# Will this change to a Trainium2 kernel pass its check?

The kernel runs 3 model parts in a row (persimmon, moonl, qwen317) on the 8 cores of one Trainium2 chip. It is written with Tile and Bass and kept as a source tree under src/, which a build step joins into one file. The check builds it, runs it in the instruction-level simulator with the race detector on, and compares the outputs with a reference. The source before the change passes.

## The change

~~~diff
--- a/src/common/job.py
+++ b/src/common/job.py
@@ -13,7 +13,7 @@
         self.early, self.late = tc.alloc_semaphore("section_open"), tc.alloc_semaphore("section_result")
         self.stream = Stream(self, depth=12)
         self.exchange = Exchange(self)
-        self.rank, self.rank_on_act = self.sp.partition_id(), self.act.partition_id()
+        self.rank = self.sp.partition_id()
         self.done, self.results, self.sends = None, [], 0
     @contextmanager
     def section(self):
--- a/src/persimmon/norm_in.py
+++ b/src/persimmon/norm_in.py
@@ -1,47 +1,52 @@
 from concourse import mybir
 from src.common.flip import flip_rows
 from src.common.norms import layer_stats, part_stats
-from src.common.order import hold
+from src.common.order import Ring, Slot, hold
 from src.persimmon.config import BLOCKS, EPS
 Op, Act = mybir.AluOpType, mybir.ActivationFunctionType
-ROWS = 48
-ON_ACT = (2, 5, 8, 11, 14)
-def columns(job):
+ON_ACT = (2, 3, 4, 5)
+def columns(job, landed):
     m = job.mem
     job.touch(m.norm_cols16, m.norm_cols)
-    hold(job.dve, *job.norm_cols_marks)
+    hold(job.dve, landed)
     job.norm_cols_ready = job.V.tick(job.dve.tensor_copy(m.norm_cols[:], m.norm_cols16[:]))
-def norm_half(job, half, arrived):
-    m, dve = job.mem, job.dve
-    x, out = getattr(m, f"rows{half}"), getattr(m, f"normed{half}")
-    job.touch(x, out, m.room)
-    hold(dve, *arrived)
-    parts = [(i, x[:, 512 * i : 512 * i + 512]) for i in range(4)]
-    last = part_stats(job, parts, m.room[:ROWS, :])
-    mean, scale, ready = layer_stats(job, last, EPS, m.room[:ROWS, :])
-    hold(dve, ready)
-    return job.V.tick(dve.tensor_scalar(out[:], x[:], mean, scale, Op.subtract, Op.mult))
-def flip_half(job, half, normed, banks):
-    m = job.mem
-    src, out = getattr(m, f"normed{half}"), getattr(m, f"firstT{half}")
-    job.touch(src, m.norm_cols)
-    hold(job.dve, job.norm_cols_ready)
-    hold(job.act, job.norm_cols_ready)
-    block = lambda k: src[:].rearrange("p (c k) -> p k c", k=BLOCKS)[:, k, :]
-    gain, bias = (lambda k: m.norm_cols[:, 0, k : k + 1]), (lambda k: m.norm_cols[:, 1, k : k + 1])
-    marks, _ = flip_rows(job, block, ROWS, BLOCKS, banks, out, gain, bias, (normed, job.tables_ready))
-    job.result([out], marks)
-def arrange(job, half):
-    m, marks = job.mem, []
-    src = getattr(m, f"first{half}")
-    job.touch(m.hT)
-    for k in range(BLOCKS):
-        dst = m.hT[:, k, 384 * half : 384 * half + 384].rearrange("p (t r i) -> p r t i", t=3, r=8)
-        part = src[:, :, k, :].rearrange("p r (t i) -> p r t i", i=16)
-        if k in ON_ACT:
-            marks.append(job.A.tick(job.act.activation(dst, part, Act.Copy)))
+class Entry:
+    def __init__(self, job):
+        m = job.mem
+        self.job, self.rooms, self.rows = job, Ring([Slot(m.room), Slot(m.room2)]), Ring([Slot(m.normed0), Slot(m.normed1)])
+        self.tile, self.flipped = {}, {}
+    def stats(self, t):
+        job, room, x = self.job, self.rooms.next(), getattr(self.job.mem, f"input{t}")
+        job.touch(room.t, x)
+        hold(job.dve, job.x_marks[t], room.free)
+        self.tile[t] = x, room, part_stats(job, [(i, x[:, 512 * i : 512 * i + 512]) for i in range(4)], room.t[:])
+    def root(self, t):
+        x, room, last = self.tile[t]
+        self.tile[t] = x, room, layer_stats(self.job, last, EPS, room.t[:])
+    def norm(self, t):
+        job, act, dve = self.job, self.job.act, self.job.dve
+        (x, room, (mean, scale, ready)), rows = self.tile[t], self.rows.next()
+        job.touch(rows.t)
+        if t in ON_ACT:
+            shift = room.t[:, 28:29]
+            hold(dve, ready)
+            shifted = job.V.tick(dve.tensor_scalar(shift, mean, scale, -1.0, Op.mult, Op.mult))
+            hold(act, shifted, rows.free)
+            room.free = job.A.tick(act.activation(rows.t[:], x[:], Act.Identity, bias=shift, scale=scale))
         else:
-            marks.append(job.V.tick(job.dve.tensor_copy(dst, part)))
-    job.result([src], [marks[-1], marks[-2]])
-    return marks
+            hold(dve, ready, rows.free)
+            room.free = job.V.tick(dve.tensor_scalar(rows.t[:], x[:], mean, scale, Op.subtract, Op.mult))
+        self.tile[t] = rows, room.free
+    def flip(self, t, banks):
+        job, m, (rows, normed) = self.job, self.job.mem, self.tile[t]
+        job.touch(m.norm_cols, m.hT, rows.t)
+        if t == 0:
+            hold(job.dve, job.norm_cols_ready)
+            hold(job.act, job.norm_cols_ready)
+        blocks = rows.t[:].rearrange("p (c k) -> p k c", k=BLOCKS)
+        out = m.hT[:, :, 128 * t : 128 * t + 128]
+        gain, bias = (lambda k: m.norm_cols[:, 0, k : k + 1]), (lambda k: m.norm_cols[:, 1, k : k + 1])
+        marks, rows.free = flip_rows(job, lambda k: blocks[:, k, :], 128, BLOCKS, banks, out, gain, bias, (normed, job.tables_ready))
+        self.flipped[t] = [marks[0]] * (BLOCKS // 2) + [marks[1]] * (BLOCKS // 2)
+        return rows.free
 
--- a/src/persimmon/opening.py
+++ b/src/persimmon/opening.py
@@ -7,47 +7,36 @@
 class Opening:
     def __init__(self, job):
         m = self.mem = job.mem
-        self.job = job
-        job.touch(m.rows0, m.rows1)
-        batches = [Batch(job, engine, f"own_rows{half}") for half, engine in enumerate((job.sp, job.act))]
-        for j in range(3):
-            for half, batch in enumerate(batches):
-                plan.load_own_rows(job, half, j, batch)
-        self.own = [[b.landed()] for b in batches]
-        plan.load_norm_columns(job)
-        job.wqkv_marks = [[], []]
+        self.job, job.x_marks, job.wqkv_marks = job, [], [[], []]
+        plan.load_tile(job, 0)
         plan.load_projections(job, 0)
+        plan.load_tile(job, 1)
         plan.load_projections(job, 1)
+        for t in range(2, 6):
+            plan.load_tile(job, t)
         tables.load(job)
-        self.rows, self.angles = Batch(job, job.act, "rows_landed"), Batch(job, job.act, "angles_landed")
+        columns, self.rows, self.angles = (Batch(job, job.act, f"{n}_landed") for n in ("columns", "rows", "angles"))
+        plan.load_norm_columns(job, columns)
         plan.load_rows(job, self.rows, self.angles)
+        plan.load_own_rows(job)
+        plan.load_weights(job)
         job.act.preload_act_table_set("natural_log_exp_and_others")
         norms.constants(job)
+        tables.cast(job)
+        norm_in.columns(job, columns.landed())
         job.v_marks, job.qkT_marks = [None] * 6, [None] * 6
         clear(job)
-        self.rotation, self.sets, self.full, self.flipped = Rotation(job), {}, {}, {}
-    def norm(self, half):
-        job, m = self.job, self.mem
-        normed = norm_in.norm_half(job, half, self.own[half])
-        if not half:
-            tables.cast(job)
-            norm_in.columns(job)
-        norm_in.flip_half(job, half, normed, m.banks[4:6] if half else m.banks[6:8])
+        self.entry, self.rotation, self.sets, self.full = norm_in.Entry(job), Rotation(job), {}, {}
     def spread(self, vectors):
         tables.vectors(self.job, vectors)
         spread_rows(self.job, self.rows.landed(), self.angles.landed(), self.mem.banks[6:8])
         turn_tables(self.job)
-    def arrange(self, half):
-        marks = norm_in.arrange(self.job, half)
-        if half:
-            plan.load_weights(self.job, marks[-2:])
-        self.flipped.update(dict.fromkeys(range(3 * half, 3 * half + 3), marks))
     def banks(self, t):
         return (self.mem.banks[t], self.mem.banks[3 + t]) if t < 3 else (self.mem.banks[1], self.mem.banks[3])
-    def all(self, t):
-        self.full[t] = project(self.job, t, self.flipped[t], *self.banks(t))
+    def part(self, t, blocks):
+        self.full[t] = project(self.job, t, self.entry.flipped[t], *self.banks(t), blocks)
     def quarter(self, t, i):
-        self.full[t] = project(self.job, t, self.flipped[t], *self.banks(t), range(4 * i, 4 * i + 4))
+        self.part(t, range(4 * i, 4 * i + 4))
     def begin(self, t):
         self.sets[t] = self.rotation.begin(t, self.full[t], *self.banks(t))
     def measure(self, t):
@@ -56,22 +45,42 @@
         self.rotation.finish(self.sets[t])
     def flip(self, t, bank):
         self.rotation.flip(t, self.sets[t], self.mem.banks[bank])
+    def enter(self, t):
+        return self.entry.flip(t, self.mem.banks[6:8])
+    def ready(self, t):
+        self.entry.root(t)
+        self.entry.norm(t)
+        if t < 5:
+            self.entry.stats(t + 1)
+    def around(self, t):
+        self.part(t, range(0, 8))
+        self.enter(t + 1)
+        self.part(t, range(8, 16))
     def projections(self, vectors):
-        self.arrange(0)
-        self.all(0)
+        self.entry.stats(0)
+        self.ready(0)
+        self.enter(0)
+        self.ready(1)
+        self.around(0)
         self.spread(vectors)
+        self.ready(2)
         self.begin(0)
-        self.all(1)
-        self.arrange(1)
+        self.around(1)
+        self.ready(3)
         self.measure(0)
         self.begin(1)
         self.finish(0)
-        self.all(2)
+        self.around(2)
+        self.ready(4)
         self.measure(1)
         self.begin(2)
         self.finish(1)
         self.flip(0, 7)
         tables.columns(self.job, self.mem.banks[6])
+        self.enter(4)
+        self.ready(5)
+    def last_tile(self):
+        plan.load_down(self.job, [self.enter(5)])
     def close(self):
         plan.load_bias_rows(self.job, [self.sets[5].summed, self.sets[5].ready])
         plan.load_base(self.job, [self.full[5]])
--- a/src/persimmon/plan.py
+++ b/src/persimmon/plan.py
@@ -10,8 +10,8 @@
 VECTORS = [f"persimmon_{n}" for n in ("g_m", "b_m", "b_up")]
 def place(mem):
     put = mem.place
-    put("first0", (128, 8, 16, 48), BF16, 0, (0, 0))
-    put("first1", (128, 8, 16, 48), BF16, 12288, (0, 0))
+    for t in range(6):
+        put(f"input{t}", (128, 2048), BF16, 4096 * t, (0, 0))
     put("gathered0", (128, 8, 16, 32), BF16, 24576, (1, 4))
     put("gathered1", (128, 8, 16, 16), BF16, 32768, (1, 4))
     put("gathered2", (128, 8, 16, 48), BF16, 36864, (1, 4))
@@ -21,7 +21,7 @@
     put("wqkv", (128, 3, 16, 256), BF16, 49152, (0, 0))
     put("wup", (128, 16, 1024), BF16, 73728, (0, 4))
     put("wdn0", (128, 2, 2048), BF16, 106496, (3, 6))
-    put("wdn1", (128, 6, 2048), BF16, 114688, (0, 6))
+    put("wdn1", (128, 6, 2048), BF16, 114688, (0.5, 6))
     put("qz", (128, 4, 768), BF16, 106496, (0, 2))
     put("wo", (128, 2, 2048), BF16, 139264, (0, 2))
     put("kT", (128, 2, 768), BF16, 147456, (1, 2))
@@ -42,8 +42,8 @@
     put("norm_cols16", (128, 2, 16), BF16, 179968, (0, 0))
     put("norm_cols", (128, 2, 16), F32, 180032, (0, 0))
     put("qkv_bias", (128, 768), BF16, 195072, (0.5, 0.5))
-    put("normed0", (48, 2048), BF16, 147456, (0, 0))
-    put("normed1", (48, 2048), BF16, 173056, (0, 0))
+    put("normed0", (128, 2048), BF16, 131072, (0, 0))
+    put("normed1", (128, 2048), BF16, 135168, (0, 0))
     put("table32", (128, 608), F32, 181248, (0, 0))
     put("vec_rows", (128, 128), BF16, 186048, (0, 0))
     put("base0", (49, 2048), BF16, 49152, (1, 2))
@@ -54,8 +54,6 @@
     attend.place(mem, "p_", 173056, (1, 2))
     for i in range(3):
         put(f"send{i}", (128, 2048), BF16, 181248 + 4096 * i, (1, 10))
-    put("firstT0", (128, 16, 48), BF16, 193536, (0, 0))
-    put("firstT1", (128, 16, 48), BF16, 195072, (0, 0))
     put("flipped0", (128, 16, 32), BF16, 193536, (1, 4))
     put("flipped1", (128, 16, 16), BF16, 194560, (1, 4))
     put("flipped2", (128, 16, 48), BF16, 195072, (1, 4))
@@ -70,11 +68,15 @@
     put("room", (128, 32), F32, 210528, (0, 11))
     put("room2", (128, 32), F32, 210656, (0, 11))
     put("eps", (128, 2), F32, 210784, (0, 11))
-def load_norm_columns(job):
+def load_tile(job, t):
+    x = getattr(job.mem, f"input{t}")
+    job.touch(x)
+    job.x_marks.append(job.stream.load(x[:], job.ins["persimmon_x"][128 * t : 128 * t + 128, :]))
+def load_norm_columns(job, batch):
     m, ins = job.mem, job.ins
     job.touch(m.norm_cols16)
-    cols = ((j, ins[f"persimmon_{n}"].rearrange("(p k) -> p k", k=16)) for j, n in enumerate(("g_a", "b_a")))
-    job.norm_cols_marks = [job.stream.load(m.norm_cols16[:, j, :], src) for j, src in cols]
+    for j, n in enumerate(("g_a", "b_a")):
+        batch.load(m.norm_cols16[:, j, :], ins[f"persimmon_{n}"].rearrange("(p k) -> p k", k=16))
 def load_projections(job, part):
     m, ks = job.mem, slice(8 * part, 8 * part + 8)
     job.touch(m.wqkv)
@@ -90,23 +92,31 @@
         at += src.shape[1]
     for j, n in enumerate(("cos", "sin")):
         angles.load(m.angles[:, j], ins[f"persimmon_{n}"].rearrange("(t p) c -> p t c", p=128))
-def load_weights(job, after):
+def load_weights(job):
     m, ins, load = job.mem, job.ins, job.stream.load
-    job.touch(m.wo, m.wup, m.wdn1)
+    job.touch(m.wo, m.wup)
     wo = ins["persimmon_w_o"].rearrange("(k p) c -> p k c", p=128)
-    job.wo_marks = [load(m.wo[:, k, :], wo[:, k, :], after) for k in range(2)]
+    job.wo_marks = [load(m.wo[:, k, :], wo[:, k, :]) for k in range(2)]
     wup = ins["persimmon_w_up"].rearrange("(k p) c -> p k c", p=128)
     job.wup_marks = [load(m.wup[:, 4 * k : 4 * k + 4, :], wup[:, 4 * k : 4 * k + 4, :]) for k in range(4)]
-    wdn = ins["persimmon_w_down"].rearrange("(k p) c -> p k c", p=128)
-    job.wdn_marks = [load(m.wdn1[:, 2 * k - 2 : 2 * k, :], wdn[:, 2 * k : 2 * k + 2, :]) for k in range(1, 4)]
+def load_down(job, after):
+    m = job.mem
+    job.touch(m.wdn1)
+    wdn = job.ins["persimmon_w_down"].rearrange("(k p) c -> p k c", p=128)
+    parts = ((m.wdn1[:, 2 * k - 2 : 2 * k, :], wdn[:, 2 * k : 2 * k + 2, :]) for k in range(1, 4))
+    job.wdn_marks = [job.stream.load(dst, src, after) for dst, src in parts]
 def load_down_rest(job, after):
     job.touch(job.mem.wdn0)
     wdn = job.ins["persimmon_w_down"].rearrange("(k p) c -> p k c", p=128)
     job.wdn_marks.append(job.stream.load(job.mem.wdn0[:], wdn[:, :2, :], after))
-def load_own_rows(job, half, j, batch):
-    rows, first = getattr(job.mem, f"rows{half}"), job.rank if batch.engine is job.sp else job.rank_on_act
-    row = first * 16 + 128 * (3 * half + j)
-    batch.load(rows[16 * j : 16 * j + 16, :], job.ins["persimmon_x"][bass.ds(row, 16), :])
+def load_own_rows(job):
+    m = job.mem
+    job.touch(m.rows0, m.rows1)
+    job.own_marks = [[], []]
+    for t in range(6):
+        rows, j = getattr(m, f"rows{t // 3}"), t % 3
+        src = job.ins["persimmon_x"][bass.ds(job.rank * 16 + 128 * t, 16), :]
+        job.own_marks[t // 3].append(job.stream.load(rows[16 * j : 16 * j + 16, :], src))
 def load_base(job, after):
     m, ins = job.mem, job.ins
     job.touch(m.base0)
--- a/src/persimmon/program.py
+++ b/src/persimmon/program.py
@@ -3,27 +3,22 @@
 from src.persimmon import attention, middle, mlp
 from src.persimmon.opening import Opening
 def opening(job, vectors):
-    m, x, waiting = job.mem, job.exchange, []
+    waiting = []
     def step():
         done = next(steps)
         if done:
             job.result([done[1]], done[2])
             waiting.append(done[:2])
-    with x.block([m.first0[:], m.first1[:]], sends=2):
-        with job.section():
-            first = Opening(job)
-            first.norm(0)
-        x.gather(m.first0[:], m.firstT0[:])
-        with job.section():
-            first.norm(1)
-        x.gather(m.first1[:], m.firstT1[:])
     with job.section():
+        first = Opening(job)
         first.projections(vectors)
         steps = attention.begin(job).tiles(range(6), job.send_rows)
         advance(steps, 2)
         for t in (3, 4, 5):
             for i in range(4):
                 first.quarter(t, i)
+                if (t, i) == (3, 0):
+                    first.last_tile()
                 step()
                 if i == 0:
                     first.flip(t - 2, 7)
@@ -40,9 +35,9 @@
         step()
         first.flip(5, 7)
         first.close()
-    return first.own, steps, waiting
-def attention_and_up(job, own, steps, waiting, begun, raised):
-    m, x = job.mem, job.exchange
+    return steps, waiting
+def attention_and_up(job, steps, waiting, begun, raised):
+    m, x, own = job.mem, job.exchange, job.own_marks
     received = m.numbered("recv", range(6))
     def sums(group, n, bank):
         return middle.sum_rows(job, group, own[0], Ring([m.banks[bank]]), range(n, n + 1), True)
~~~

## Review

In place() of src/persimmon/plan.py the diff adds input0 to input5, moves normed0 and normed1 to new offsets, and lets the lifetime of wdn1 start at 0.5. Which other tensors in place() lie on bytes 0 to 24576, 106496 to 139264 and 147456 onwards, and in which phases do they live?

~~~text
$ cat -n src/persimmon/plan.py | sed -n '1,80p'
1	import concourse.bass as bass
2	from src.common import attend
3	from src.common.arena import BF16, F32
4	EIGHT = ("core_a", "core_b", "hbm")
5	SHARDS = {
6	    **{f"persimmon_w_{n}": (None, EIGHT) for n in ("q", "k", "v", "up")},
7	    **{f"persimmon_b_{n}": (EIGHT,) for n in ("q", "k", "v", "up")},
8	    **{f"persimmon_w_{n}": (EIGHT, None) for n in ("o", "down")},
9	}
10	VECTORS = [f"persimmon_{n}" for n in ("g_m", "b_m", "b_up")]
11	def place(mem):
12	    put = mem.place
13	    put("first0", (128, 8, 16, 48), BF16, 0, (0, 0))
14	    put("first1", (128, 8, 16, 48), BF16, 12288, (0, 0))
15	    put("gathered0", (128, 8, 16, 32), BF16, 24576, (1, 4))
16	    put("gathered1", (128, 8, 16, 16), BF16, 32768, (1, 4))
17	    put("gathered2", (128, 8, 16, 48), BF16, 36864, (1, 4))
18	    put("hT", (128, 16, 768), BF16, 24576, (0, 0))
19	    for i in range(6):
20	        put(f"recv{i}", (128, 2048), BF16, 4096 * i, (1, 11))
21	    put("wqkv", (128, 3, 16, 256), BF16, 49152, (0, 0))
22	    put("wup", (128, 16, 1024), BF16, 73728, (0, 4))
23	    put("wdn0", (128, 2, 2048), BF16, 106496, (3, 6))
24	    put("wdn1", (128, 6, 2048), BF16, 114688, (0, 6))
25	    put("qz", (128, 4, 768), BF16, 106496, (0, 2))
26	    put("wo", (128, 2, 2048), BF16, 139264, (0, 2))
27	    put("kT", (128, 2, 768), BF16, 147456, (1, 2))
28	    put("v", (128, 6, 256), BF16, 153600, (0, 2))
29	    put("hidT", (128, 8, 6, 128), BF16, 139264, (3, 6))
30	    for i in range(2):
31	        put(f"qk{i}", (128, 8, 64), F32, 156672 + 2048 * i, (0, 0))
32	        put(f"turned{i}", (128, 8, 64), F32, 160768 + 2048 * i, (0, 0))
33	        put(f"squares{i}", (128, 8, 64), F32, 164864 + 2048 * i, (0, 0))
34	        put(f"crossed{i}", (128, 8, 32), F32, 168960 + 1024 * i, (0, 0))
35	        put(f"qkr{i}", (128, 512), BF16, 171008 + 1024 * i, (0, 0))
36	        put(f"qk_sums{i}", (128, 16), F32, 180288 + 64 * i, (0, 1))
37	    put("turn_a", (128, 6, 2, 64), F32, 206432, (0.5, 0.5))
38	    put("turn_b", (128, 6, 2, 32), F32, 193536, (0.5, 0.5))
39	    put("angles", (128, 2, 6, 16), BF16, 177792, (0, 0))
40	    put("head_gain", (128, 2, 64), F32, 183744, (0, 0))
41	    put("small_rows", (1, 896), BF16, 184256, (0, 0))
42	    put("norm_cols16", (128, 2, 16), BF16, 179968, (0, 0))
43	    put("norm_cols", (128, 2, 16), F32, 180032, (0, 0))
44	    put("qkv_bias", (128, 768), BF16, 195072, (0.5, 0.5))
45	    put("normed0", (48, 2048), BF16, 147456, (0, 0))
46	    put("normed1", (48, 2048), BF16, 173056, (0, 0))
47	    put("table32", (128, 608), F32, 181248, (0, 0))
48	    put("vec_rows", (128, 128), BF16, 186048, (0, 0))
49	    put("base0", (49, 2048), BF16, 49152, (1, 2))
50	    put("res0", (48, 2048), F32, 156672, (1, 5))
51	    put("res1", (48, 2048), F32, 164864, (1, 7))
52	    for i in range(2):
53	        put(f"relu{i}", (128, 384), F32, 151552 + 1536 * i, (3, 4))
54	    attend.place(mem, "p_", 173056, (1, 2))
55	    for i in range(3):
56	        put(f"send{i}", (128, 2048), BF16, 181248 + 4096 * i, (1, 10))
57	    put("firstT0", (128, 16, 48), BF16, 193536, (0, 0))
58	    put("firstT1", (128, 16, 48), BF16, 195072, (0, 0))
59	    put("flipped0", (128, 16, 32), BF16, 193536, (1, 4))
60	    put("flipped1", (128, 16, 16), BF16, 194560, (1, 4))
61	    put("flipped2", (128, 16, 48), BF16, 195072, (1, 4))
62	    put("rows0", (48, 2048), BF16, 196608, (0, 11))
63	    put("rows1", (48, 2048), BF16, 200704, (0, 11))
64	    for t, at in enumerate((98304, 102400, 173056, 177152, 24576, 28672)):
65	        put(f"page{t}", (128, 2048), BF16, at, (9, 9) if t < 2 else (10, 10))
66	    put("table16", (128, 608), BF16, 204800, (0, 11))
67	    put("vec_cols", (128, 128), F32, 212032, (0, 11))
68	    put("bias_rows", (33, 2048), BF16, 206432, (1, 7))
69	    put("ones", (33, 128), BF16, 211776, (0, 7))
70	    put("room", (128, 32), F32, 210528, (0, 11))
71	    put("room2", (128, 32), F32, 210656, (0, 11))
72	    put("eps", (128, 2), F32, 210784, (0, 11))
73	def load_norm_columns(job):
74	    m, ins = job.mem, job.ins
75	    job.touch(m.norm_cols16)
76	    cols = ((j, ins[f"persimmon_{n}"].rearrange("(p k) -> p k", k=16)) for j, n in enumerate(("g_a", "b_a")))
77	    job.norm_cols_marks = [job.stream.load(m.norm_cols16[:, j, :], src) for j, src in cols]
78	def load_projections(job, part):
79	    m, ks = job.mem, slice(8 * part, 8 * part + 8)
80	    job.touch(m.wqkv)
~~~

Lines 13 to 72 show wdn1 from 114688 for 6 times 4096 bytes, ending at 139264; its last two blocks would lie on the new normed0 and normed1. Among the remaining hazards are the lost wait on rows, the new column 28 of room from the diff, the shared Entry rings, PSUM banks, semaphores and queue order. Which columns of room do part_stats and layer_stats of src/common/norms.py, imported in the diff, use?

~~~text
$ cat -n src/common/norms.py | sed -n '1,70p'
1	from concourse import mybir
2	from src.common.order import hold
3	Act = mybir.ActivationFunctionType
4	EPS = {1e-5: 0, 1e-6: 1}
5	def constants(job):
6	    job.touch(job.mem.eps)
7	    for eps, at in EPS.items():
8	        job.eps_ready = job.V.tick(job.dve.memset(job.mem.eps[:, at : at + 1], eps))
9	def inverse_root(job, out, src, scale, eps, ready, first=0):
10	    act, A = job.act, job.A
11	    job.touch(job.mem.eps)
12	    hold(act, ready, job.eps_ready)
13	    bias = job.mem.eps[first : first + out.shape[0], EPS[eps] : EPS[eps] + 1]
14	    last = A.tick(act.activation(out, src, Act.Ln, bias=bias, scale=scale))
15	    hold(act, last)
16	    return A.tick(act.activation(out, out, Act.Exp, scale=-0.5))
17	def part_stats(job, parts, room):
18	    for i, part in parts:
19	        last = job.V.tick(job.dve.bn_stats(room[:, 6 * i : 6 * i + 6], part))
20	    return last
21	def layer_stats(job, last, eps, room, first=0):
22	    dve, V = job.dve, job.V
23	    hold(dve, last)
24	    last = V.tick(dve.bn_aggr(room[:, 24:26], room[:, :24]))
25	    return room[:, 24:25], room[:, 26:27], inverse_root(job, room[:, 26:27], room[:, 25:26], 1.0, eps, last, first)
~~~

The same lines of place() put wdn1 over both new normed tiles, so the return value of Entry.flip guards the weight load. Where are flip_rows, Ring, Slot, hold, Batch and Stream defined, so that both sides of the waits can be read?

~~~text
$ grep -rnE 'def |^class ' src/common
src/common/flip.py:4:def flip_rows(job, block, rows, blocks, banks, out, gain, bias=None, wait=(), keep=slice(None)):
src/common/products.py:4:def partial_sums(job, banks, rows, blocks, weights, chunks, out, wait=(), tokens=128):
src/common/warm.py:2:def keep(job, bank, n):
src/common/arena.py:7:class Bank:
src/common/arena.py:8:    def __init__(self, pair, half):
src/common/arena.py:13:class Arena:
src/common/arena.py:14:    def __init__(self, nc):
src/common/arena.py:19:    def place(self, name, shape, dtype, at, phases):
src/common/arena.py:30:    def __getattr__(self, name):
src/common/arena.py:32:    def numbered(self, name, numbers):
src/common/arena.py:34:    def ring(self, *numbers):
src/common/stream.py:2:class Stream:
src/common/stream.py:3:    def __init__(self, job, depth):
src/common/stream.py:6:    def load(self, dst, src, after=()):
src/common/stream.py:14:class Batch:
src/common/stream.py:15:    def __init__(self, job, engine, name):
src/common/stream.py:17:    def load(self, dst, src):
src/common/stream.py:20:    def landed(self):
src/common/tables.py:10:def load(job):
src/common/tables.py:21:def cast(job):
src/common/tables.py:28:def adder(job, tile, rows):
src/common/tables.py:31:def own(job, rows):
src/common/tables.py:33:def swap(job):
src/common/tables.py:35:def vectors(job, names):
src/common/tables.py:45:def columns(job, bank):
src/common/tables.py:52:def column(job, name, k):
src/common/order.py:2:class Mark(NamedTuple):
src/common/order.py:5:class Clock:
src/common/order.py:6:    def __init__(self, tc, name):
src/common/order.py:8:    def tick(self, inst):
src/common/order.py:12:    def last(self):
src/common/order.py:14:def hold(engine, *marks):
src/common/order.py:18:class Ring:
src/common/order.py:19:    def __init__(self, items):
src/common/order.py:21:    def next(self):
src/common/order.py:24:class Slot:
src/common/order.py:25:    def __init__(self, t):
src/common/fold.py:5:def fold(job, received, rows, chunks, banks, base, out, bias=None, first_row=0, by_act=None):
src/common/exchange.py:6:class Exchange:
src/common/exchange.py:7:    def __init__(self, job):
(71 lines in all)
~~~

norms.py lines 19 to 25 use columns 0 to 26, so column 28 of the 32 in room is free; layer_stats holds the mark of the last bn_stats. The list of definitions locates flip_rows at src/common/flip.py line 4. Which mark does flip_rows return as second value and which banks, reader engines and marks does it use?

~~~text
$ cat -n src/common/flip.py | sed -n '1,40p'
1	from concourse import mybir
2	from src.common.order import hold
3	Op, Act = mybir.AluOpType, mybir.ActivationFunctionType
4	def flip_rows(job, block, rows, blocks, banks, out, gain, bias=None, wait=(), keep=slice(None)):
5	    pe, half, marks = job.pe, (blocks + 1) // 2, []
6	    runs = lambda ap: ap.rearrange("p (j i) -> p j i", i=16)
7	    job.touch(job.mem.table16)
8	    hold(pe, *wait)
9	    for which, bank in enumerate(banks):
10	        ks = range(half) if which == 0 else range(half, blocks)
11	        job.touch(bank.pair)
12	        hold(pe, bank.free)
13	        for at, k in enumerate(ks):
14	            last = pe.transpose(bank.b16[:, rows * at : rows * at + rows], block(k), job.ident[:rows, :rows])
15	        full = job.P.tick(last)
16	        hold(job.dve if which else job.act, full)
17	        for at, k in enumerate(ks):
18	            piece, dst = runs(bank.b16[:, rows * at : rows * at + rows])[:, keep], runs(out[:, k, :])
19	            if which == 0:
20	                last = job.act.activation(dst, piece, Act.Identity, bias=bias(k) if bias else 0.0, scale=gain(k))
21	            elif bias:
22	                last = job.dve.tensor_scalar(dst, piece, gain(k), bias(k), Op.mult, Op.add)
23	            else:
24	                last = job.dve.tensor_scalar(dst, piece, gain(k), None, Op.mult)
25	        bank.free = (job.V if which else job.A).tick(last)
26	        marks.append(bank.free)
27	    return marks, full
~~~

The list of definitions named the class Arena in src/common/arena.py from line 13. How does place() turn phases into tiles and lifetimes, and what refuses or permits tiles with phases 0, 0.5 and 1 on the same bytes?

~~~text
$ cat -n src/common/arena.py | sed -n '1,50p'
1	from concourse import mybir
2	from src.common.order import Ring
3	F32, BF16 = mybir.dt.float32, mybir.dt.bfloat16
4	SIZE = {F32: 4, BF16: 2}
5	BASE = 16512
6	BYTES = 212736
7	class Bank:
8	    def __init__(self, pair, half):
9	        self.pair = pair
10	        self.f32 = pair[:, 512 * half : 512 * half + 512]
11	        self.b16 = self.f32.bitcast(BF16)
12	        self.free = None
13	class Arena:
14	    def __init__(self, nc):
15	        self.nc, self.placed, self.mem = nc, [], {}
16	        self.slab = nc.alloc_sbuf_tensor("slab", [128, BYTES], mybir.dt.uint8)
17	        self.pairs = [nc.alloc_psum_tensor(f"pair{i}", [128, 1024], F32) for i in range(4)]
18	        self.banks = [Bank(self.pairs[i // 2], i % 2) for i in range(8)]
19	    def place(self, name, shape, dtype, at, phases):
20	        size = SIZE[dtype]
21	        for n in shape[1:]:
22	            size *= n
23	        assert at % 32 == 0 and at + size <= BYTES, (name, at, size)
24	        for other, lo, hi, first, last in self.placed:
25	            apart = at >= hi or lo >= at + size or phases[0] > last or first > phases[1]
26	            assert apart, f"{name} at {at}+{size} meets {other} at {lo}..{hi}"
27	        self.placed.append((name, at, at + size, *phases))
28	        self.mem[name] = self.nc.alloc_sbuf_tensor_at(name, list(shape), dtype, offset=BASE + at)
29	        return self.mem[name]
30	    def __getattr__(self, name):
31	        return self.__dict__["mem"][name]
32	    def numbered(self, name, numbers):
33	        return [self.mem[f"{name}{i}"] for i in numbers]
34	    def ring(self, *numbers):
35	        return Ring(self.banks[i] for i in numbers)
~~~

The first hunk of the diff is in src/common/job.py. What do touch, result and section require of a tile that outlives a section, now that two sections are dropped?

~~~text
$ cat -n src/common/job.py | sed -n '1,75p'
1	from contextlib import contextmanager
2	from src.common.arena import Arena
3	from src.common.exchange import Exchange
4	from src.common.order import Clock, hold
5	from src.common.stream import Stream
6	class Job:
7	    def __init__(self, tc, ins, outs):
8	        self.tc, self.nc, self.ins, self.outs = tc, tc.nc, ins, outs
9	        nc = tc.nc
10	        self.pe, self.dve, self.act, self.pool, self.sp = nc.tensor, nc.vector, nc.scalar, nc.gpsimd, nc.sync
11	        self.P, self.V, self.A, self.G = (Clock(tc, f"{n}_count") for n in ("pe", "dve", "act", "pool"))
12	        self.mem = Arena(nc)
13	        self.early, self.late = tc.alloc_semaphore("section_open"), tc.alloc_semaphore("section_result")
14	        self.stream = Stream(self, depth=12)
15	        self.exchange = Exchange(self)
16	        self.rank, self.rank_on_act = self.sp.partition_id(), self.act.partition_id()
17	        self.done, self.results, self.sends = None, [], 0
18	    @contextmanager
19	    def section(self):
20	        self.done, self.results = {(self.early, 1): [], (self.late, 1): []}, []
21	        with self.tc.tile_critical(done=self.done):
22	            self.pe.nop().then_inc(self.early, 1)
23	            yield
24	            hold(self.pool, *self.results)
25	            self.pool.nop().then_inc(self.late, 1)
26	        self.done = None
27	    def send_rows(self):
28	        self.sends = self.sends % 3 + 1
29	        return getattr(self.mem, f"send{self.sends - 1}")
30	    def touch(self, *tensors):
31	        listed = self.done[self.early, 1]
32	        for t in tensors:
33	            if all(t.name != x.name for x in listed):
34	                listed.append(t[:])
35	    def result(self, tensors, marks):
36	        self.done[self.late, 1] += [t[:] for t in tensors]
37	        self.results += marks
~~~

Opening in src/persimmon/opening.py, printed only as hunks in the diff, uses Rotation and project. What does its helper clear look like as a whole?

~~~text
$ cat -n src/persimmon/rotate.py | sed -n '1,80p'
1	from concourse import mybir
2	from src.common.norms import inverse_root
3	from src.common.order import Ring, hold
4	from src.persimmon.config import EPS, HEAD, SCALE, TILES, TURN
5	Op, Act = mybir.AluOpType, mybir.ActivationFunctionType
6	AX = mybir.AxisListType
7	PARTS = ((slice(0, TURN), slice(TURN, 2 * TURN), -1.0), (slice(TURN, 2 * TURN), slice(0, TURN), 1.0))
8	def spread_rows(job, landed, angles_landed, banks):
9	    m, pe = job.mem, job.pe
10	    job.touch(m.ones, m.small_rows, m.qkv_bias, m.head_gain, *(b.pair for b in banks))
11	    job.ones_ready = job.V.tick(job.dve.memset(m.ones[:], 1.0))
12	    hold(pe, job.ones_ready, landed)
13	    pe.matmul(banks[0].f32, m.ones[:1, :], m.small_rows[:, :512], start=True, stop=True)
14	    full = job.P.tick(pe.matmul(banks[1].f32[:, :384], m.ones[:1, :], m.small_rows[:, 512:], start=True, stop=True))
15	    hold(job.dve, full)
16	    banks[0].free = job.V.tick(job.dve.tensor_copy(m.qkv_bias[:, :512], banks[0].f32))
17	    hold(job.act, full)
18	    job.act.activation(m.qkv_bias[:, 512:], banks[1].f32[:, :256], Act.Copy)
19	    gains = m.head_gain[:].rearrange("p j e -> p (j e)")
20	    banks[1].free = job.A.tick(job.act.activation(gains, banks[1].f32[:, 256:384], Act.Copy))
21	    job.spread_marks = [banks[0].free, banks[1].free]
22	    job.angles_landed = angles_landed
23	def tables(job):
24	    m, pool, G = job.mem, job.pool, job.G
25	    job.touch(m.turn_a, m.turn_b, m.angles, m.head_gain)
26	    hold(pool, *job.spread_marks, job.angles_landed)
27	    cos, sin = m.angles[:, 0], m.angles[:, 1]
28	    for j, scale in ((0, SCALE), (1, 1.0)):
29	        every = lambda cut: m.head_gain[:, j, cut].unsqueeze(1).broadcast_to([128, TILES, cut.stop - cut.start])
30	        rest = slice(2 * TURN, HEAD)
31	        for to, other, sign in PARTS:
32	            pool.tensor_tensor(m.turn_a[:, :, j, to], cos, every(to), Op.mult)
33	            last = G.tick(pool.tensor_tensor(m.turn_b[:, :, j, to], sin, every(other), Op.mult))
34	            hold(pool, last)
35	            last = G.tick(pool.tensor_scalar(m.turn_b[:, :, j, to], m.turn_b[:, :, j, to], sign * scale, None, Op.mult))
36	        last = G.tick(pool.tensor_copy(m.turn_a[:, :, j, rest], every(rest)))
37	        if scale != 1.0:
38	            hold(pool, last)
39	            last = G.tick(pool.tensor_scalar(m.turn_a[:, :, j, :], m.turn_a[:, :, j, :], scale, None, Op.mult))
40	    job.turn_ready = last
41	def clear(job):
42	    m = job.mem
43	    job.touch(m.qz)
44	    for half in range(2):
45	        other = slice(64 - 64 * half, 128 - 64 * half)
46	        job.q_cleared = job.G.tick(job.pool.memset(m.qz[other, half::2, :], 0.0))
47	        hold(job.pool, job.q_cleared)
48	class Scratch:
49	    def __init__(self, m, i):
50	        self.qk, self.turned, self.squares = (getattr(m, f"{n}{i}") for n in ("qk", "turned", "squares"))
51	        self.crossed, self.qkr, self.sums = (getattr(m, f"{n}{i}") for n in ("crossed", "qkr", "qk_sums"))
52	        self.squared = self.reduced = self.summed = self.flipped = self.ready = None
53	class Rotation:
54	    def __init__(self, job):
55	        self.job, self.sets = job, Ring([Scratch(job.mem, i) for i in range(2)])
56	    def begin(self, t, full, qk_bank, v_bank):
57	        job, m, s = self.job, self.job.mem, self.sets.next()
58	        dve, act, pool = job.dve, job.act, job.pool
59	        job.touch(m.qkv_bias, m.v, m.turn_a, m.turn_b, qk_bank.pair, v_bank.pair)
60	        job.touch(s.qk, s.turned, s.squares, s.crossed)
61	        hold(dve, full, s.squared, s.summed, *job.spread_marks)
62	        flat = s.qk[:].rearrange("p h e -> p (h e)")
63	        qk = qk_bank.free = job.V.tick(dve.tensor_tensor(flat, qk_bank.f32, m.qkv_bias[:, :512], Op.add))
64	        hold(act, qk, s.reduced)
65	        s.squared = job.A.tick(act.activation(s.squares[:], s.qk[:], Act.Square))
66	        v_bank.free = job.V.tick(dve.tensor_tensor(m.v[:, t, :], v_bank.f32[:, :256], m.qkv_bias[:, 512:], Op.add))
67	        job.v_marks[t] = v_bank.free
68	        four = lambda ap: ap.rearrange("p (j h) e -> p j h e", j=2)
69	        spread = lambda ap: ap.unsqueeze(2).broadcast_to([128, 2, 4, ap.shape[-1]])
70	        hold(pool, qk, job.turn_ready, s.ready)
71	        turned = job.G.tick(pool.tensor_tensor(four(s.turned[:]), four(s.qk[:]), spread(m.turn_a[:, t]), Op.mult))
72	        for to, other, _ in PARTS:
73	            crossed = four(s.crossed[:, :, to])
74	            last = job.G.tick(pool.tensor_tensor(crossed, four(s.qk[:, :, other]), spread(m.turn_b[:, t, :, to]), Op.mult))
75	        hold(pool, turned, last)
76	        both = s.turned[:, :, : 2 * TURN]
77	        s.summed = job.G.tick(pool.tensor_tensor(both, both, s.crossed[:], Op.add))
78	        return s
79	    def measure(self, s):
80	        job, dve = self.job, self.job.dve
~~~

rotate.py line 12 makes PE wait for ones_ready and landed, with no bank.free, before lines 13 and 14 write banks 6 and 7; flip.py lines 16 to 26 read the first bank on ACT, the second on DVE. The new projections() calls tables.vectors between enter(1) and spread_rows. Does tables.vectors, or the load and cast, make PE or DVE wait for ACT?

~~~text
$ cat -n src/common/tables.py | sed -n '1,60p'
1	import numpy as np
2	from src.common.arena import BF16, F32
3	from src.common.order import hold
4	from src.common.stream import Batch
5	P = 128
6	OUT_OF_SIGHT = -1e30
7	SEL = 80
8	SWAP = 2 * P + 2 * SEL + 16
9	OWN = SWAP + P
10	def load(job):
11	    table = np.zeros((P, OWN + 48), np.float32)
12	    table[:, :P] = np.eye(P)
13	    table[:, P : 2 * P] = np.where(np.arange(P)[:, None] >= np.arange(P)[None, :], 0.0, OUT_OF_SIGHT)
14	    table[np.arange(P), 2 * P + SEL + np.arange(P) % 16] = 1.0
15	    table[np.arange(P), SWAP + (np.arange(P) ^ 32)] = 1.0
16	    table[:48, OWN:], table[48, OWN:] = np.eye(48), 1.0
17	    source = job.nc.inline_tensor(table, name="tables")
18	    batch = Batch(job, job.act, "tables_landed")
19	    batch.load(job.mem.table32[:], source[:, :])
20	    job.table_landed = batch.landed()
21	def cast(job):
22	    m = job.mem
23	    job.touch(m.table32, m.table16)
24	    hold(job.dve, job.table_landed)
25	    job.tables_ready = job.V.tick(job.dve.tensor_copy(m.table16[:], m.table32[:]))
26	    job.ident = m.table16[:, :P]
27	    job.causal = m.table16[:, P : 2 * P]
28	def adder(job, tile, rows):
29	    start = 2 * P + SEL - 16 * tile
30	    return job.mem.table16[:, start : start + rows]
31	def own(job, rows):
32	    return job.mem.table16[:49, OWN : OWN + rows]
33	def swap(job):
34	    return job.mem.table16[:, SWAP : SWAP + P]
35	def vectors(job, names):
36	    m, at, first = job.mem, 0, {}
37	    job.touch(m.vec_rows)
38	    batch = Batch(job, job.act, "vectors_landed")
39	    for name in names:
40	        src = job.ins[name]
41	        n = src.shape[0] // P
42	        batch.load(m.vec_rows[at : at + n, :], src.rearrange("(n p) -> n p", p=P))
43	        first[name], at = at, at + n
44	    job.vec_first, job.vec_count, job.vec_landed = first, at, batch.landed()
45	def columns(job, bank):
46	    m, n = job.mem, job.vec_count
47	    job.touch(m.vec_rows, m.vec_cols, bank.pair)
48	    hold(job.pe, job.tables_ready, job.vec_landed, bank.free)
49	    flipped = job.P.tick(job.pe.transpose(bank.b16[:, :n], m.vec_rows[:n, :], job.ident[:n, :n]))
50	    hold(job.dve, flipped)
51	    bank.free = job.cols_ready = job.V.tick(job.dve.tensor_copy(m.vec_cols[:, :n], bank.b16[:, :n]))
52	def column(job, name, k):
53	    at = job.vec_first[name] + k
54	    return job.mem.vec_cols[:, at : at + 1]
~~~

The diff calls project(job, t, marks, bank, bank, blocks) for blocks 8 to 15 between enter(1) and spread. In which file and lines is project defined, and which marks does PE hold there?

~~~text
$ grep -rnE 'def project|hold\(pe|hold\(job\.pe' src
src/qwen317/project.py:6:def project(job, bank):
src/qwen317/project.py:9:    hold(pe, job.h3_ready, bank.free, *job.wqkv3_marks)
src/qwen317/enter.py:17:    hold(pe, job.turn3_ready)
src/qwen317/enter.py:21:        hold(pe, bank.free)
src/qwen317/enter.py:41:    hold(pe, bank.free, *copies)
src/qwen317/finish.py:22:    hold(pe, mixed, job.wo3_mark, bank.free)
src/qwen317/finish.py:34:    hold(pe, bank.free, job.turn3_ready)
src/qwen317/prepare.py:8:    hold(pe, bank.free, job.kcache_marks[pair // 2])
src/qwen317/attend.py:14:    hold(pe, job.qk3_ready, flip_bank.free)
src/qwen317/attend.py:22:    hold(pe, flip_bank.free, bank.free, *job.key_marks)
src/qwen317/attend.py:45:    hold(pe, softened, flip_bank.free)
src/qwen317/attend.py:53:    hold(pe, flip_bank.free, bank.free, *job.vcache_marks)
src/qwen317/attend.py:64:    hold(pe, ready, flip_bank.free)
src/moonl/mlp.py:16:        hold(pe, *job.wgu_marks)
src/moonl/mlp.py:21:                hold(pe, bank.free)
src/moonl/project.py:19:        hold(pe, job.widened, bank.free)
src/moonl/project.py:41:        hold(pe, bank.free)
src/moonl/project.py:56:        hold(pe, *job.wq2_marks)
src/moonl/project.py:70:        hold(pe, copied, swapped.free)
src/moonl/project.py:99:        hold(pe, job.wlift_mark, self.moved)
src/moonl/project.py:111:            hold(pe, bank.free)
src/moonl/enter.py:44:    hold(pe, *flipped, job.wkv_mark, bank.free)
src/moonl/enter.py:67:    hold(pe, ready, flip_bank.free)
src/common/flip.py:8:    hold(pe, *wait)
src/common/flip.py:12:        hold(pe, bank.free)
src/common/products.py:6:    hold(pe, *wait)
src/common/products.py:10:        hold(pe, bank.free)
src/common/warm.py:5:        hold(job.pe, job.tables_ready, bank.free)
src/common/tables.py:48:    hold(job.pe, job.tables_ready, job.vec_landed, bank.free)
src/common/fold.py:11:        hold(pe, bank.free)
src/common/attend.py:59:        hold(pe, *(b.free for b in u.banks), *self.view.score_marks(u.tile))
src/common/attend.py:87:        hold(pe, ready, u.bank.free)
src/common/attend.py:98:        hold(pe, u.bank.free, *view.value_marks(u.tile))
src/common/attend.py:100:            hold(pe, self.mix_bank.free)
src/common/attend.py:117:        hold(pe, mixed, bank.free, *view.out_marks)
src/persimmon/tail.py:9:    hold(job.pe, job.bias_row_marks[1], job.ones_ready)
src/persimmon/opening.py:59:    def projections(self, vectors):
src/persimmon/mlp.py:16:                hold(pe, job.wup_marks[k // 4])
src/persimmon/mlp.py:35:        hold(job.pe, bank.free)
src/persimmon/middle.py:22:        hold(job.pe, *job.base_marks)
(47 lines in all)
~~~

The list of definitions named Mark, Clock, hold, Ring and Slot in src/common/order.py. How does hold treat marks of value None, several marks of one clock and marks already waited for?

~~~text
$ cat -n src/common/order.py | sed -n '1,40p'
1	from typing import NamedTuple
2	class Mark(NamedTuple):
3	    sem: object
4	    n: int
5	class Clock:
6	    def __init__(self, tc, name):
7	        self.sem, self.n = tc.alloc_semaphore(name), 0
8	    def tick(self, inst):
9	        inst.then_inc(self.sem, 1)
10	        self.n += 1
11	        return Mark(self.sem, self.n)
12	    def last(self):
13	        return Mark(self.sem, self.n)
14	def hold(engine, *marks):
15	    for m in marks:
16	        if m is not None:
17	            engine.wait_ge(m.sem, m.n)
18	class Ring:
19	    def __init__(self, items):
20	        self.items, self.k = list(items), 0
21	    def next(self):
22	        self.k += 1
23	        return self.items[(self.k - 1) % len(self.items)]
24	class Slot:
25	    def __init__(self, t):
26	        self.t, self.free = t, None
~~~

The new wdn1, input and own-row loads pass through Stream, and the row, angle and column loads through Batch, both in src/common/stream.py. Which queues issue them, how many may be in flight, and can a held load block later loads or count wrongly?

~~~text
$ cat -n src/common/stream.py | sed -n '1,35p'
1	from src.common.order import Mark, hold
2	class Stream:
3	    def __init__(self, job, depth):
4	        self.job, self.depth, self.count = job, depth, 0
5	        self.sems = [job.tc.alloc_semaphore(f"load{i}") for i in range(depth)]
6	    def load(self, dst, src, after=()):
7	        sp, lap, sem = self.job.sp, self.count // self.depth, self.sems[self.count % self.depth]
8	        if lap:
9	            sp.wait_ge(sem, 16 * lap)
10	        hold(sp, *after)
11	        sp.dma_start(dst, src).then_inc(sem, 16)
12	        self.count += 1
13	        return Mark(sem, 16 * lap + 16)
14	class Batch:
15	    def __init__(self, job, engine, name):
16	        self.engine, self.sem, self.count = engine, job.tc.alloc_semaphore(name), 0
17	    def load(self, dst, src):
18	        self.engine.dma_start(dst, src).then_inc(self.sem, 16)
19	        self.count += 1
20	    def landed(self):
21	        return Mark(self.sem, 16 * self.count)
~~~

order.py lines 14 to 17 wait only for given marks; tables.vectors only issues loads on ACT; Stream waits lap by lap on sp. The 40 printed lines of 47 did not show the project of src/persimmon. Which marks does PE hold there between enter(1) and spread, and can one of them cover the ACT read of bank 6?

~~~text
$ grep -rnE 'project|hold\(.*(pe,|marks|flipped)|Ring\(|last_tile' src/persimmon
src/persimmon/norm_in.py:12:    hold(job.dve, *job.norm_cols_marks)
src/persimmon/tail.py:9:    hold(job.pe, job.bias_row_marks[1], job.ones_ready)
src/persimmon/opening.py:4:from src.persimmon.qkv import project
src/persimmon/opening.py:19:        plan.load_projections(job, 0)
src/persimmon/opening.py:20:        plan.load_projections(job, 1)
src/persimmon/opening.py:48:        self.full[t] = project(self.job, t, self.flipped[t], *self.banks(t))
src/persimmon/opening.py:50:        self.full[t] = project(self.job, t, self.flipped[t], *self.banks(t), range(4 * i, 4 * i + 4))
src/persimmon/opening.py:59:    def projections(self, vectors):
src/persimmon/mlp.py:10:        self.relus = Ring([Slot(m.relu0), Slot(m.relu1)])
src/persimmon/mlp.py:16:                hold(pe, job.wup_marks[k // 4])
src/persimmon/mlp.py:35:        hold(job.pe, bank.free)
src/persimmon/plan.py:78:def load_projections(job, part):
src/persimmon/middle.py:22:        hold(job.pe, *job.base_marks)
src/persimmon/middle.py:26:        hold(job.pe, job.bias_row_marks[0], job.ones_ready)
src/persimmon/middle.py:35:    hold(job.dve, *marks)
src/persimmon/program.py:21:        first.projections(vectors)
src/persimmon/program.py:48:        return middle.sum_rows(job, group, own[0], Ring([m.banks[bank]]), range(n, n + 1), True)
src/persimmon/rotate.py:12:    hold(pe, job.ones_ready, landed)
src/persimmon/rotate.py:26:    hold(pool, *job.spread_marks, job.angles_landed)
src/persimmon/rotate.py:55:        self.job, self.sets = job, Ring([Scratch(job.mem, i) for i in range(2)])
src/persimmon/rotate.py:61:        hold(dve, full, s.squared, s.summed, *job.spread_marks)
src/persimmon/rotate.py:89:        hold(dve, s.measured, s.summed, s.flipped)
src/persimmon/rotate.py:96:        hold(pe, s.ready, bank.free)
src/persimmon/rotate.py:100:        hold(job.act, s.flipped)
src/persimmon/qkv.py:3:def project(job, t, flipped, qk_bank, v_bank, blocks=range(BLOCKS)):
src/persimmon/qkv.py:7:        hold(pe, qk_bank.free, v_bank.free)
src/persimmon/qkv.py:9:        hold(pe, flipped[k])
src/persimmon/qkv.py:11:            hold(pe, *job.wqkv_marks[k // 8])
~~~

The holds of PE in qkv.py lines 7 to 11 name the free marks of the two given banks, flipped[k] and weight marks. For tile 0 those banks are 0 and 3, and flipped[0] comes from enter(0), so no mark of enter(1) is held. The question now is whether the check reports the missing order of the ACT read and the PE write on bank 6.

## Verdict

1. The change drops the sharded opening. Each core norms six tiles, and Entry.flip uses banks 6 and 7. projections() runs enter(1) inside around(0), then spread.
2. The old code flipped half 0 in banks 6 and 7 in an earlier section, whose result carried its marks; spread came in a later section.
3. PSUM bank 6: flip.py:16-26 reads the first bank on ACT (mark on A), the second on DVE. rotate.py:12 holds PE for ones_ready and landed, not for bank.free, then line 13 writes bank 6. The ones_ready memset follows the bank 7 reads of enter(1) on DVE, so bank 7 is covered. The ACT reads of bank 6 are not: for blocks 8 to 15 the holds in qkv.py:7-11 name at most banks 0 and 3, flipped[0] of enter(0) and weights; tables.vectors only issues loads. It fires.
4. wdn1 ends at 139264, over normed0 and normed1. load_down holds the P mark of enter(5) (flip.py:15, 27), which follows the PE reads of enter(4). This is closed.
5. room: norms.py:17-25 uses columns 0 to 26, column 28 is free. room.free and rows.free guard the rings. This is closed.
6. Stream waits for each lap (stream.py:8-9) and Batch semaphores are separate; the held load_down may delay later sp loads. Its mark comes from PE work issued before it, a block likely does not arise.
7. recv0 to recv5 lie over the inputs from phase 1. The exchange was not read; this stays open, likely guarded. Step 3 weighs most: data race.

Forecast: data race.

## The check

~~~text
tile_stack_persimmon_moonl_qwen317.py: 43 modules, 2175 lines
E   concourse.bass_interp.WorkerRaceCondition: Worker process crashed during simulation: 1 (exit code 1), 2 (exit code 1), 3 (exit code 1), 4 (exit code 1), 5 (exit code 1), 6 (exit code 1), 7 (exit code 1), 8 (exit code 1)
E   Worker 1 raised bass_rust.PsumBankConflict: PSUM bank conflict (core 0): PE WRITE(pair3) and the earlier Activation READ(pair3) both use PSUM bank 6, partitions 0-31, and nothing orders them: the earlier instruction is Activation instruction #30 and engine PE is only synchronized with Activation instructions through #22. Two engines may not access one 2048-byte PSUM bank within the same 32-partition quadrant at the same time, reads included and whether or not their bytes overlap (here partitions 0-127 on Activation and 0-127 on PE): the bank is one single-ported RAM per partition and the hardware does not arbitrate. On trn2 the NEFF runs to completion and NRT reports TRAINIUM_NC_ERROR_TYPE_PSUM_COLLISION (NRT_EXEC_COMPLETED_WITH_ERR, code 1004), a colliding read can return corrupted data and a colliding Activation or DVE write is mostly dropped; measured for every pairing of a PE write, an Activation read or write and a DVE read or write in one block, clean across quadrants and across banks. Order the two with a semaphore wait, or put them on different banks. (neuron-cc's schedul
E   Prior Instruction I-449 : ACT Activation out=[dt.bfloat16@timed_kernel/hT_105_set+5504:[[12288, 128], [1, 128]]] in=[dt.bfloat16@pair3_set+896:[[2048, 128], [1, 128]], dt.float32@timed_kernel/norm_cols_139_set+23:[[32, 128], [1, 1]], dt.float32@timed_kernel/norm_cols_139_set+7:[[32, 128], [1, 1]], 0] func=ActivationFunctionType.Identity  update:S[act_count]++1 layer=timed_kernel
E   Current Instruction I-504 :  PE Matmult wait:S[rows_landed]>=80 out=[dt.float32@pair3_set:[[1024, 128], [1, 512]]] in=[dt.bfloat16@timed_kernel/small_rows_137_set:[[896, 1], [1, 512]], dt.bfloat16@timed_kernel/ones_174_set:[[128, 1], [1, 128]]] start_tensor_calc=True stop_tensor_calc=True tile_size=(32, 128) tile_position=(0, 0)  layer=timed_kernel
E   Prior READ AP: PhysicalAccessPattern(ap=[[2048, 128], [1, 128]], offset=896, dtype=dt.bfloat16, dynamic_ap_info=None, memref='pair3', memsetref='pair3_set', shape_register=None, bass_ap=None)
E   Current WRITE AP: PhysicalAccessPattern(ap=[[1024, 128], [1, 512]], offset=0, dtype=dt.float32, dynamic_ap_info=None, memref='pair3', memsetref='pair3_set', shape_register=None, bass_ap=None)
E   Prior Instruction Traceback:
E     File "test_sim_stack_persimmon_moonl_qwen317.py", line 1161, in test_tile_stack_persimmon_moonl_qwen317
E       _rtest()
E     File "test_sim_stack_persimmon_moonl_qwen317.py", line 867, in test_tile_stack_persimmon_moonl_qwen317
E       _ret = tile_stack_persimmon_moonl_qwen317_kernel(tc, ins, outs)
E     File "src/main.py:9, in tile_stack_persimmon_moonl_qwen317_kernel
E       schedule__run(common_job__Job(tc, ins, outs))
E     File "src/schedule.py:23, in schedule__run
E       opened = persimmon_program__opening(job, schedule__VECTORS)
E     File "src/persimmon/program.py:14, in persimmon_program__opening
E       first.projections(vectors)
E     File "src/persimmon/opening.py:64, in projections
E       self.around(0)
E     File "src/persimmon/opening.py:57, in around
E       self.enter(t + 1)
E     File "src/persimmon/opening.py:49, in enter
E       return self.entry.flip(t, self.mem.banks[6:8])
E     File "src/persimmon/norm_in.py:49, in flip
E       marks, rows.free = common_flip__flip_rows(job, lambda k: blocks[:, k, :], 128, persimmon_config__BLOCKS, banks, out, gain, bias, (normed, job.tables_ready))
E     File "src/common/flip.py:20, in common_flip__flip_rows
E       last = job.act.activation(dst, piece, common_flip__Act.Identity, bias=bias(k) if bias else 0.0, scale=gain(k))
E   Current Instruction Traceback:
E     File "test_sim_stack_persimmon_moonl_qwen317.py", line 1161, in test_tile_stack_persimmon_moonl_qwen317
E       _rtest()
E     File "test_sim_stack_persimmon_moonl_qwen317.py", line 867, in test_tile_stack_persimmon_moonl_qwen317
E       _ret = tile_stack_persimmon_moonl_qwen317_kernel(tc, ins, outs)
E     File "src/main.py:9, in tile_stack_persimmon_moonl_qwen317_kernel
E       schedule__run(common_job__Job(tc, ins, outs))
E     File "src/schedule.py:23, in schedule__run
E       opened = persimmon_program__opening(job, schedule__VECTORS)
E     File "src/persimmon/program.py:14, in persimmon_program__opening
E       first.projections(vectors)
E     File "src/persimmon/opening.py:65, in projections
E       self.spread(vectors)
...
E       persimmon_rotate__spread_rows(self.job, self.rows.landed(), self.angles.landed(), self.mem.banks[6:8])
E     File "src/persimmon/rotate.py:13, in persimmon_rotate__spread_rows
E       pe.matmul(banks[0].f32, m.ones[:1, :], m.small_rows[:, :512], start=True, stop=True)
E   (The other workers' errors are in this exception's `raised`, and on stderr.)
1 failed
~~~

## Finding the cause

The check reported the PSUM conflict on bank 6 between the ACT read at flip.py:20 and the PE matmul at rotate.py:13, as step 3 of the verdict had it. Lines 9 to 14 of rotate.py, printed earlier, decide the place of the missing wait. Does adding the banks' free marks there clear the message?

The message names the PE write at rotate.py:13 into PSUM bank 6 and the earlier ACT read at flip.py:20, issued by enter(1) in around(0). ACT instruction 30 is the last of that flip, while PE is synchronized with ACT through 22 only. flip_rows stores the ACT mark in banks[0].free, yet spread_rows at rotate.py:12 holds PE for ones_ready, a DVE mark, and landed, a load mark. Blocks 8 to 15 of project hold flipped[0], marks of enter(0). In the diff, around(0) runs enter(1) and then blocks 8 to 15, and spread() follows in projections(); formerly the flip of half 0 ended in its own section before spread, and half 1 used banks 4 and 5.

~~~diff
--- a/src/persimmon/rotate.py
+++ b/src/persimmon/rotate.py
@@ -9,7 +9,7 @@
     m, pe = job.mem, job.pe
     job.touch(m.ones, m.small_rows, m.qkv_bias, m.head_gain, *(b.pair for b in banks))
     job.ones_ready = job.V.tick(job.dve.memset(m.ones[:], 1.0))
-    hold(pe, job.ones_ready, landed)
+    hold(pe, job.ones_ready, landed, *(b.free for b in banks))
     pe.matmul(banks[0].f32, m.ones[:1, :], m.small_rows[:, :512], start=True, stop=True)
     full = job.P.tick(pe.matmul(banks[1].f32[:, :384], m.ones[:1, :], m.small_rows[:, 512:], start=True, stop=True))
     hold(job.dve, full)
~~~

PE waits for the ACT mark of bank 6 and the DVE mark of bank 7 before it writes either, so this conflict should go. No cycle arises. The check likely passes; the part not read is the exchange over the input tiles.

~~~text
tile_stack_persimmon_moonl_qwen317.py: 43 modules, 2175 lines
Relative error of output 0 in the simulator: 3.857e-03
Relative error of output 1 in the simulator: 5.337e-03
Relative error of output 2 in the simulator: 5.160e-03
1 passed
~~~

## Why

The changed kernel fails on PSUM bank 6. In around(0), enter(1) runs flip_rows on banks 6 and 7; at src/common/flip.py line 20 ACT reads bank 6, and the mark of its last read is stored in bank.free. Blocks 8 to 15 of tile 0 follow, then spread_rows in src/persimmon/rotate.py writes bank 6 from PE at line 13, though line 12 held PE only for ones_ready, a DVE mark, and landed, a load mark. The check reported ACT instruction 30, with PE synchronized through 22. With both banks' free marks added to line 12 it passed; the runs do not isolate the mark of bank 6 from that of bank 7. In these runs spread_rows without those marks held while the flip into banks 6 and 7 lay in an earlier section, failed after enter(1) in the same section, and held there with them.

Read before the verdict: src/persimmon/plan.py:1-80, src/common/norms.py:1-70, src/common/flip.py:1-40, src/common/arena.py:1-50, src/common/job.py:1-75, src/persimmon/rotate.py:1-80, src/common/tables.py:1-60, src/common/order.py:1-40, src/common/stream.py:1-35.
